# Will this change to a Trainium2 kernel pass its check?

The kernel runs 4 model parts in a row (deberta, vae, musicgen, opt350) on the 8 cores of one Trainium2 chip. It is written with Tile and Bass and kept as a source tree under src/, which a build step joins into one file. The check builds it, runs it in the instruction-level simulator with the race detector on, and compares the outputs with a reference. The source before the change passes.

## The change

~~~diff
--- a/src/common/norms.py
+++ b/src/common/norms.py
@@ -25,27 +25,27 @@
         if k:
             each(k - 1)
     each(2 * n - 1)
-def few_columns(kit, v, vb, mean, rstd, out, gain, bias, eps, key):
+def few_columns(kit, ps, scratch, out, gain, bias, eps, key):
     nc = kit.nc
-    _, tiles, cols = v.shape
+    vb, c, mean, rstd = scratch
+    _, tiles, cols = ps.shape
     size = tiles * P
     spread = lambda t: t.unsqueeze(1).to_broadcast([P, tiles, cols])
     wide = lambda t: t.unsqueeze(2).to_broadcast([P, tiles, cols])
-    sums = []
-    for i in range(2):
-        if sums:
-            nc.vector.tensor_scalar_mul(mean, sums[0][:], 1.0 / size)
-            nc.vector.tensor_sub(v, v, spread(mean))
-            nc.vector.tensor_mul(vb, v, v)
-        else:
-            nc.vector.tensor_copy(vb, v)
-        sums.append(kit.bank(key, [P, cols], i=i))
+    def add_up(i):
+        total = kit.bank(key, [P, cols], i=i)
         for k in range(tiles):
-            nc.tensor.matmul(sums[-1][:], kit.ones[:], vb[:, k, :], start=k == 0, stop=k == tiles - 1)
-    nc.vector.tensor_mul(v, v, wide(gain))
-    ln_exp(kit, rstd, sums[1][:], 1.0 / size, eps)
-    nc.vector.tensor_mul(v, v, spread(rstd))
-    nc.vector.tensor_add(out, v, wide(bias))
+            nc.tensor.matmul(total[:], kit.ones[:], vb[:, k, :], start=k == 0, stop=k == tiles - 1)
+        return total[:]
+    nc.vector.tensor_copy(vb, ps)
+    nc.vector.tensor_scalar_mul(mean, add_up(0), 1.0 / size)
+    nc.vector.tensor_sub(c, ps, spread(mean))
+    nc.scalar.activation(vb, c, ACT.Square)
+    total = add_up(1)
+    nc.vector.tensor_mul(c, c, wide(gain))
+    ln_exp(kit, rstd, total, 1.0 / size, eps)
+    nc.vector.tensor_mul(c, c, spread(rstd))
+    nc.vector.tensor_add(out, c, wide(bias))
 def ln_exp(kit, out, x, scale, eps):
     a = kit.nc.scalar
     a.activation(out, x, ACT.Ln, bias=kit.eps[:, eps : eps + 1], scale=scale)
--- a/src/deberta/qkv.py
+++ b/src/deberta/qkv.py
@@ -1,5 +1,6 @@
+import concourse.bass as bass
 from src.common import order, warm
-from src.common.kit import ALU, BF16, ds
+from src.common.kit import ALU, BF16
 from src.common.matmul import accumulate
 from src.deberta import biases
 from src.deberta.config import D, KB, KT
@@ -22,7 +23,9 @@
                 self.nc.tensor.transpose(ps[:, k, :], self.kit.state["d_xn"][b][:, k:D:KT], self.kit.ident[:])
             copy = self.nc.scalar.copy if b % 2 else self.nc.vector.tensor_copy
             copy(self.xT[:, :, 128 * b : 128 * b + 128], ps[:])
-            self.nc.vector.tensor_copy(self.xTq[:, :, 64 * b : 64 * b + 64], ps[:, :, ds(self.kit.pid("vector") // 4 * 64, 64)])
+            low = self.xT[:, :, 128 * b : 128 * b + 64]
+            own = bass.AP(low.tensor, low.offset + self.kit.pid("vector") // 4 * 64, low.ap, dep_tracking_offset=low.offset)
+            self.nc.vector.tensor_copy(self.xTq[:, :, 64 * b : 64 * b + 64], own)
             self.turns += 1
     def keys(self, c0, n, w, bias, i):
         ps = self.kit.bank("d.k", [128, n], i=i)
--- a/src/musicgen/ffn.py
+++ b/src/musicgen/ffn.py
@@ -35,7 +35,7 @@
         out = part[:, 4 * half : 4 * half + 4, :].rearrange("p a b -> p (a b)")
         nc.vector.scalar_tensor_tensor(out, x[:, cols], 0.125, ps[:], ALU.mult, ALU.add)
     (st["m_parts"],) = kit.post.scatter("m_part", (part[:], "R p S c -> S p R c"))
-    warm.up(kit, "m.warm", 6, 1)
+    warm.up(kit, "m.warm", 12, 1)
 def finish(kit):
     nc, total = kit.nc, kit.sb("m_sum")
     ps = kit.bank("m.sum", [128, 128])
--- a/src/opt350/attention.py
+++ b/src/opt350/attention.py
@@ -59,24 +59,26 @@
     meanwhile()
     warm.up(kit, "o.warm", 5)
     return mixes
-def layer_norm(kit, i, v, out, gain, bias):
-    scratch = kit.sb("o_ln", copy=i)
-    norms.few_columns(
-        kit, v[:], kit.sb("o_vb", copy=i)[:], scratch[:, 0, :], scratch[:, 1, :], out[:],
-        VECS.span(kit, gain, KT), VECS.span(kit, bias, KT), EPS, "o.ln",
-    )
+def begin(kit, ps, x, row):
+    nc = kit.nc
+    nc.tensor.matmul(ps[:].rearrange("p k c -> p (k c)"), kit.ident[:], x[:].rearrange("p k c -> p (k c)"), start=True, stop=False)
+    for f in range(KT):
+        nc.tensor.matmul(ps[:, f, :], row[0:1, 128 * f : 128 * f + 128], kit.ones[0:1, 0:B], start=False, stop=False)
+def layer_norm(kit, i, ps, out, gain, bias):
+    small = kit.sb("o_ln", copy=i)
+    scratch = (kit.sb("o_vb", copy=i)[:], kit.sb("o_v", copy=i)[:], small[:, 0, :], small[:, 1, :])
+    norms.few_columns(kit, ps[:], scratch, out[:], VECS.span(kit, gain, KT), VECS.span(kit, bias, KT), EPS, "o.ln")
 def run(kit, meanwhile):
     nc, st = kit.nc, kit.state
     queries_and_keys(kit)
     mixes = attend(kit, meanwhile)
-    v, x1 = kit.sb("o_v"), kit.sb("o_x1")
-    nc.vector.tensor_add(v[:], st["o_xT"][:], VECS.span(kit, "b_o", KT).unsqueeze(2).to_broadcast([128, KT, B]))
-    ps = kit.bank("o.wo", [128, KT, B])
+    x1 = st["o_x1"] = kit.sb("o_x1")
+    ps, mms = kit.bank("o.wo", [128, KT, B]), []
+    begin(kit, ps, st["o_xT"], st["o_bo"])
     for f in range(KT):
-        mms = accumulate(nc, ps[:, f, :], ((st["o_wo"][:, k, 128 * f : 128 * f + 128], mixes[:, k, :]) for k in range(KT)))
-        if f == 0:
-            kit.mark("o_mix", mms[0])
-    nc.vector.tensor_add(v[:], v[:], ps[:])
-    layer_norm(kit, 0, v, x1, "g_a", "b_a")
-    st["o_x1"] = x1
+        for k in range(KT):
+            w = st["o_wo"][:, k, 128 * f : 128 * f + 128]
+            mms.append(nc.tensor.matmul(ps[:, f, :], w, mixes[:, k, :], start=False, stop=f == k == KT - 1))
+    kit.mark("o_mix", mms[0])
+    layer_norm(kit, 0, ps, x1, "g_a", "b_a")
 
--- a/src/opt350/ffn.py
+++ b/src/opt350/ffn.py
@@ -1,7 +1,7 @@
 from src.common import warm
 from src.common.kit import BF16
 from src.common.matmul import accumulate
-from src.opt350.attention import layer_norm
+from src.opt350.attention import begin, layer_norm
 from src.opt350.config import B, D, FT, KT
 from src.opt350.plan import VECS
 def run(kit):
@@ -19,15 +19,14 @@
     part = kit.sb("o_part")
     nc.vector.tensor_copy(part[:], ps[:])
     (parts,) = kit.post.gather("o_part", (part[:], "R p k c -> S p R k c"))
-    warm.up(kit, "o.warm", 10, 1)
-    v = kit.sb("o_v", copy=1)
-    base = kit.sb("o_v", copy=0)
-    nc.vector.tensor_add(base[:], x1[:], VECS.span(kit, "b_down", KT).unsqueeze(2).to_broadcast([128, KT, B]))
     ps = kit.bank("o.sum", [128, KT, B])
-    accumulate(nc, ps[:], ((kit.ident[:], parts[:, r]) for r in range(8)))
-    nc.vector.tensor_add(v[:], ps[:], base[:])
+    begin(kit, ps, x1, st["o_bdown"])
+    warm.up(kit, "o.warm", 9, 1)
+    flat = ps[:].rearrange("p k c -> p (k c)")
+    for r in range(8):
+        nc.tensor.matmul(flat, kit.ident[:], parts[:, r].rearrange("p k c -> p (k c)"), start=False, stop=r == 7)
     y3T = kit.sb("o_y3T")
-    layer_norm(kit, 1, v, y3T, "g_m", "b_m")
+    layer_norm(kit, 1, ps, y3T, "g_m", "b_m")
     ps = kit.bank("o.y3", [B, D], BF16)
     for k in range(KT):
         nc.tensor.transpose(ps[:, 128 * k : 128 * k + 128], y3T[:, k, :], kit.ident[:])
--- a/src/opt350/load.py
+++ b/src/opt350/load.py
@@ -12,7 +12,7 @@
     return parts
 VECTORS = [vectors(VECS)]
 EARLY = [Load("o_K", cache_parts("opt350_k_past")), Load("o_V", cache_parts("opt350_v_past"))]
-FIRST = [tiles("o_w" + n, "opt350_w_" + n) for n in ("q", "k", "v")] + [row("o_bv", "opt350_b_v"), tiles("o_wo", "opt350_w_o", 4)]
+FIRST = [tiles("o_w" + n, "opt350_w_" + n) for n in ("q", "k", "v")] + [row("o_bo", "opt350_b_o"), row("o_bdown", "opt350_b_down"), row("o_bv", "opt350_b_v"), tiles("o_wo", "opt350_w_o", 4)]
 LATE = [tiles("o_up", "opt350_w_up"), tiles("o_down", "opt350_w_down")]
 def constants(kit):
     nc = kit.nc
--- a/src/opt350/plan.py
+++ b/src/opt350/plan.py
@@ -3,7 +3,7 @@
 from src.common.vectors import Pack, whole
 from src.opt350.config import B, D, FF, FT, KT
 VECS = Pack("o_vecs", "d_ffn", "end", [whole(k, "opt350_b_" + k, 1) for k in ("q", "k")] + [whole("b_up", "opt350_b_up", FT)] + [
-    whole(k, "opt350_" + k, KT) for k in ("b_o", "g_a", "b_a", "b_down", "g_m", "b_m")])
+    whole(k, "opt350_" + k, KT) for k in ("g_a", "b_a", "g_m", "b_m")])
 BANKS = {
     "o.vecs": (0,), "o.kT": (6, 7, 0), "o.xT": (0,), "o.qkv": (1, 2, 3), "o.s": (4,), "o.pT": (5,), "o.o": (6,), "o.wo": (0,),
     "o.ln": (6, 7), "o.up": (1,), "o.down": (2,), "o.sum": (5,), "o.y3": (3,),
@@ -17,6 +17,8 @@
         Buf("o_up", (KT, FF), BF16, "v_attn", "end"),
         Buf("o_down", (FT, D), BF16, "v_attn", "end"),
         Buf("o_bv", (128,), BF16, "v_c1", "o_qkv"),
+        Buf("o_bo", (D,), BF16, "v_c1", "o_attn"),
+        Buf("o_bdown", (D,), BF16, "v_c1", "end"),
         Buf("o_K", (B, 128), BF16, "d_attn", "m_cross"),
         Buf("o_V", (B, 128), BF16, "d_attn", "o_attn"),
         Buf("o_KT", (B, 129), BF16, "m_self", "o_attn"),
~~~

## Review

The change rewrites the OPT layer norm, adds two bias rows, alters warm counts and reads xT through a hand-made access pattern with dep_tracking_offset. Which files of src/ exist?

~~~text
$ wc -l src/*
    1 src/NAME
  206 src/build.py
   63 src/common/arena.py
   26 src/common/consts.py
   14 src/common/events.py
   63 src/common/exchange.py
   36 src/common/groupnorm.py
   28 src/common/kit.py
    4 src/common/matmul.py
   66 src/common/norms.py
   21 src/common/order.py
   12 src/common/softmax.py
   40 src/common/stream.py
   28 src/common/vectors.py
    5 src/common/warm.py
  132 src/deberta/attention.py
   21 src/deberta/biases.py
   17 src/deberta/config.py
   79 src/deberta/ffn.py
   11 src/deberta/layer.py
   43 src/deberta/load.py
   36 src/deberta/output.py
   56 src/deberta/plan.py
   82 src/deberta/qkv.py
    6 src/main.py
   99 src/musicgen/attention.py
    8 src/musicgen/config.py
   45 src/musicgen/ffn.py
    9 src/musicgen/layer.py
   33 src/musicgen/load.py
   48 src/musicgen/plan.py
   81 src/opt350/attention.py
   10 src/opt350/config.py
   36 src/opt350/ffn.py
   33 src/opt350/load.py
   44 src/opt350/plan.py
   70 src/schedule.py
   88 src/vae/attention.py
    5 src/vae/config.py
   86 src/vae/conv.py
   13 src/vae/layer.py
   33 src/vae/load.py
   49 src/vae/plan.py
 1886 total
~~~

The listing named 42 Python files, build.py among them, with OPT, DeBERTa and MusicGen in folders of their own. Where does src/opt350/plan.py place buffers o_v, o_vb, o_ln and the banks, and what are their shapes and lifetimes?

~~~text
$ cat -n src/opt350/plan.py | sed -n '1,44p'
1	from src.common.arena import Buf
2	from src.common.kit import BF16, F32
3	from src.common.vectors import Pack, whole
4	from src.opt350.config import B, D, FF, FT, KT
5	VECS = Pack("o_vecs", "d_ffn", "end", [whole(k, "opt350_b_" + k, 1) for k in ("q", "k")] + [whole("b_up", "opt350_b_up", FT)] + [
6	    whole(k, "opt350_" + k, KT) for k in ("b_o", "g_a", "b_a", "b_down", "g_m", "b_m")])
7	BANKS = {
8	    "o.vecs": (0,), "o.kT": (6, 7, 0), "o.xT": (0,), "o.qkv": (1, 2, 3), "o.s": (4,), "o.pT": (5,), "o.o": (6,), "o.wo": (0,),
9	    "o.ln": (6, 7), "o.up": (1,), "o.down": (2,), "o.sum": (5,), "o.y3": (3,),
10	    "o.warm": (1, 4),
11	}
12	def bufs():
13	    cols = (KT, B)
14	    return VECS.bufs() + [
15	        *(Buf("o_w" + n, (KT, 128), BF16, "v_c1", "o_qkv") for n in ("q", "k", "v")),
16	        Buf("o_wo", (KT, D), BF16, "v_c1", "o_attn"),
17	        Buf("o_up", (KT, FF), BF16, "v_attn", "end"),
18	        Buf("o_down", (FT, D), BF16, "v_attn", "end"),
19	        Buf("o_bv", (128,), BF16, "v_c1", "o_qkv"),
20	        Buf("o_K", (B, 128), BF16, "d_attn", "m_cross"),
21	        Buf("o_V", (B, 128), BF16, "d_attn", "o_attn"),
22	        Buf("o_KT", (B, 129), BF16, "m_self", "o_attn"),
23	        Buf("o_Q", (B, 64), BF16, "d_load", "o_attn"),
24	        Buf("o_vs", (128,), BF16, "d_load", "o_attn"),
25	        Buf("o_diag", (B, 2), BF16, "d_load", "o_attn"),
26	        Buf("o_new", (B, 2), BF16, "o_attn", "o_attn"),
27	        Buf("o_xT", cols, BF16, "o_qkv", "end"),
28	        Buf("o_P", (129,), BF16, "o_attn", "o_attn"),
29	        Buf("o_PT", (64,), BF16, "o_attn", "o_attn"),
30	        Buf("o_st", (4,), F32, "o_attn", "o_attn"),
31	        Buf("o_pn", (1,), F32, "o_attn", "o_attn"),
32	        Buf("o_mixT", (B,), BF16, "o_attn", "o_attn"),
33	        Buf("o_mixes", (8, B), BF16, "m_ffn", "o_attn"),
34	        Buf("o_v", cols, F32, "o_attn", "end", copies=2),
35	        Buf("o_vb", cols, BF16, "o_attn", "end", copies=2),
36	        Buf("o_ln", (2, B), F32, "o_attn", "end", copies=2),
37	        Buf("o_x1", cols, BF16, "o_attn", "end"),
38	        Buf("o_hf", (FT, B), F32, "o_attn", "end"),
39	        Buf("o_hid", (FT, B), BF16, "o_attn", "end"),
40	        Buf("o_part", cols, BF16, "o_attn", "end"),
41	        Buf("o_parts", (8, *cols), BF16, "o_attn", "end"),
42	        Buf("o_y3T", cols, BF16, "end", "end"),
43	        Buf("o_y3", (D,), BF16, "end", "end"),
44	    ]
~~~

The listing gave src/common/arena.py 63 lines. How are the buffers placed, and how does a lifetime guard the bytes?

~~~text
$ cat -n src/common/arena.py | sed -n '1,63p'
1	from dataclasses import dataclass
2	from concourse import mybir
3	import concourse.bass as bass
4	from src.common.kit import P
5	LIMIT = 207 * 1024
6	ALIGN = 64
7	BANK = 2048
8	@dataclass
9	class Buf:
10	    name: str
11	    shape: tuple
12	    dtype: object
13	    first: str
14	    last: str
15	    copies: int = 1
16	    offset: int = -1
17	    def bytes(self):
18	        n = mybir.dt.size(self.dtype)
19	        for d in self.shape:
20	            n *= d
21	        return -(-n // ALIGN) * ALIGN
22	def _first_fit(bufs, at):
23	    placed, offsets = [], {}
24	    for b in bufs:
25	        lo, hi, need = at[b.first], at[b.last], b.bytes() * b.copies
26	        assert lo <= hi, b.name
27	        busy = sorted((offsets[o.name], offsets[o.name] + o.bytes() * o.copies) for o in placed if at[o.first] <= hi and at[o.last] >= lo)
28	        off = 0
29	        for s, e in busy:
30	            if off + need <= s:
31	                break
32	            off = max(off, e)
33	        offsets[b.name] = off
34	        placed.append(b)
35	    return max(offsets[b.name] + b.bytes() * b.copies for b in bufs), offsets
36	def plan(bufs, stages):
37	    at = {s: i for i, s in enumerate(stages)}
38	    size, span = (lambda b: b.bytes() * b.copies), (lambda b: at[b.last] - at[b.first])
39	    keys = [lambda b: (-size(b), at[b.first]), lambda b: (-span(b), -size(b)), lambda b: -size(b) * (1 + span(b)), lambda b: (at[b.first], -size(b))]
40	    top, offsets = min((_first_fit(sorted(bufs, key=k), at) for k in keys), key=lambda r: r[0])
41	    assert top <= LIMIT, f"SBUF plan needs {top} bytes of {LIMIT}"
42	    for b in bufs:
43	        b.offset = offsets[b.name]
44	    return {b.name: b for b in bufs}
45	class Arena:
46	    def __init__(self, tc, sb_pool, ps_pool, table, banks):
47	        self.tc, self.sb_pool, self.ps_pool, self.table, self.banks = tc, sb_pool, ps_pool, table, banks
48	        self.count = 0
49	    def sb(self, name, copy=0, shape=None, dtype=None):
50	        b = self.table[name]
51	        assert copy < b.copies
52	        self.count += 1
53	        return self.sb_pool.tile(
54	            [P, *(shape or b.shape)], dtype or b.dtype, name=f"{name}_{self.count}", offset=b.offset + copy * b.bytes()
55	        )
56	    def bank(self, key, i, shape, dtype):
57	        self.count += 1
58	        return self.ps_pool.tile(list(shape), dtype, name=f"{key}_{self.count}", offset=self.banks[key][i] * BANK)
59	def pools(tc):
60	    return (
61	        tc.tile_pool(name="sb", bufs=1),
62	        tc.tile_pool(name="ps", bufs=1, space=bass.MemoryType.PSUM),
63	    )
~~~

The function plan of src/common/arena.py places by first fit over stages, up to LIMIT 207 * 1024, and o_bo and o_bdown are (D,) BF16 from v_c1. Two hazards to open: the SBUF total, and the reuse of bytes. How does src/schedule.py order stages and loads?

~~~text
$ cat -n src/schedule.py | sed -n '1,70p'
1	from src.common import arena, consts, norms, order, stream
2	from src.common.exchange import Land, Post
3	from src.deberta import config as d_config, layer as d_layer, load as d_load, output as d_output, plan as d_plan
4	from src.musicgen import config as m_config, ffn as m_ffn, layer as m_layer, load as m_load, plan as m_plan
5	from src.opt350 import attention as o_attention, config as o_config, ffn as o_ffn, load as o_load, plan as o_plan
6	from src.vae import config as v_config, conv as v_conv, layer as v_layer, load as v_load, plan as v_plan
7	STAGES = [
8	    "d_load", "d_qkv", "d_attn", "d_mix", "d_ffn", "d_out", "v_c1", "v_c2", "v_qkv", "v_attn", "v_out",
9	    "m_self", "m_cross", "m_ffn", "o_qkv", "o_attn", "end",
10	]
11	MEETINGS = [
12	    ("d_mix", [Land("d_recv")]),
13	    *((f"v_gn{i}", [Land("v_all", i, (8, 4, 4))]) for i in (0, 1)),
14	    ("v_gn2", [Land("v_all", 2, (8, 4, 2)), Land("v_xs")]),
15	    ("y0", ()),
16	    ("m_odd", [Land("m_odd", rows=64)]),
17	    ("m_mix0", [Land("m_mixes", 0)]),
18	    ("m_mix1", [Land("m_mixes", 1)]),
19	    ("y1", ()),
20	    ("m_rows", [Land("m_rows")]),
21	    ("m_part", [Land("m_parts")]),
22	    ("o_mix", [Land("o_mixes")]),
23	    ("m_sum", [Land("m_y2")]),
24	    ("o_part", [Land("o_parts")]),
25	]
26	def shard_spec():
27	    return {**d_config.SHARDS, **v_config.SHARDS, **m_config.SHARDS, **o_config.SHARDS}
28	def run(kit):
29	    bufs = consts.bufs(STAGES[0], STAGES[-1]) + d_plan.bufs() + v_plan.bufs() + m_plan.bufs() + o_plan.bufs()
30	    table = arena.plan(bufs, STAGES)
31	    banks = {**d_plan.BANKS, **v_plan.BANKS, **m_plan.BANKS, **o_plan.BANKS}
32	    sb_pool, ps_pool = arena.pools(kit.tc)
33	    with sb_pool as sb, ps_pool as ps:
34	        kit.arena = arena.Arena(kit.tc, sb, ps, table, banks)
35	        consts.build(kit)
36	        norms.table(kit)
37	        loads = d_load.LOADS + v_load.EARLY + o_load.EARLY + v_load.LOADS + m_load.LOADS + o_load.VECTORS + o_load.FIRST + m_load.LATE + o_load.LATE
38	        kit.stream = stream.Stream(kit, loads)
39	        d_layer.start(kit)
40	        constants(kit)
41	        with order.by_hand(kit):
42	            kit.post = Post(kit, MEETINGS)
43	            d_layer.run(kit, lambda k: v_conv.take(kit, k))
44	            v_plan.VECS.turn(kit, "v.vecs")
45	            v_layer.run(kit, lambda: while_second_norm(kit), [("o_bv", "v_gn0"), ("o_wo", "v_gn1")])
46	            d_output.send(kit, kit.marks["v_s"])
47	            m_layer.hand_over(kit, lambda: m_load.memory(kit))
48	            fills = [while_self_gathers, after_self, while_cross_gathers, after_cross]
49	            m_layer.run(kit, [lambda f=f: f(kit) for f in fills])
50	            o_attention.take_rows(kit)
51	            d_output.store(kit, kit.marks["o_in"])
52	            o_attention.run(kit, lambda: m_ffn.finish(kit))
53	            v_layer.store(kit, kit.marks["o_mix"])
54	            o_ffn.run(kit)
55	def constants(kit):
56	    v_load.constants(kit)
57	    m_load.constants(kit)
58	    o_load.constants(kit)
59	def while_second_norm(kit):
60	    d_output.rows(kit)
61	    m_plan.VECS.turn(kit, "m.vecs")
62	def while_self_gathers(kit):
63	    kit.stream.issue("m_wco", gate=kit.marks["m_in"])
64	    o_load.turn_keys(kit)
65	def after_self(kit):
66	    kit.stream.issue("o_down", gate=kit.marks["m_mix0"])
67	def while_cross_gathers(kit):
68	    o_plan.VECS.turn(kit, "o.vecs")
69	def after_cross(kit):
70	    v_layer.send(kit, kit.marks["m_mix1"])
~~~

src/schedule.py line 45 passes ("o_bv", "v_gn0") and ("o_wo", "v_gn1") to the VAE layer, and line 37 lists FIRST in order. Hazard: the new rows o_bo and o_bdown before o_bv change what the stream issues. How does src/common/stream.py issue and gate loads?

~~~text
$ cat -n src/common/stream.py | sed -n '1,40p'
1	from src.common import order
2	class Load:
3	    def __init__(self, buf, parts, key=None):
4	        self.buf, self.parts, self.key = buf, parts, key or buf
5	def tiles(buf, name, k=None):
6	    def parts(ins):
7	        src = ins[name][:, :].rearrange("(k p) n -> p k n", p=128)
8	        step = k or src.shape[1]
9	        return [((slice(None), slice(a, a + step)), src[:, a : a + step]) for a in range(0, src.shape[1], step)]
10	    return Load(buf, parts)
11	def row(buf, name):
12	    return Load(buf, lambda ins: [((slice(0, 1), slice(None)), ins[name][:].rearrange("(a c) -> a c", a=1))])
13	def vectors(pack):
14	    return Load(pack.name + "_rows", pack.parts)
15	RING = 12
16	class Stream:
17	    def __init__(self, kit, loads):
18	        self.kit, self.todo, self.last = kit, list(loads), None
19	        self.sems, self.count = [kit.tc.alloc_semaphore(f"stream{i}") for i in range(RING)], 0
20	    def issue(self, upto, gate=None):
21	        n = [l.key for l in self.todo].index(upto) + 1
22	        for load in self.todo[:n]:
23	            self._load(load, gate)
24	            gate = None
25	        self.todo = self.todo[n:]
26	    def _load(self, load, gate):
27	        kit = self.kit
28	        t = kit.state[load.key] = kit.sb(load.buf)
29	        sem, done = self.sems[self.count % RING], {}
30	        self.count += 1
31	        with kit.tc.tile_critical(name="load_" + load.key, done=done) as section:
32	            parts = load.parts(kit.ins)
33	            for at, src in parts:
34	                kit.nc.sync.dma_start(out=t[at], in_=src).then_inc(sem, 16)
35	            done[(sem, 16 * len(parts))] = [t]
36	        order.after(kit, section, gate, "stream gate")
37	        self.put(section)
38	    def put(self, dma):
39	        order.behind(self.kit, dma, self.last, "stream order")
40	        self.last = dma
~~~

Stream uses semaphores count % 12 (RING), so two new loads shift the semaphore of each later load. Hazard: two loads in flight on one semaphore. Where do the docs speak of done and tile_critical?

~~~text
$ grep -rnE 'tile_critical|dep_tracking_offset|done=' docs
(library or docs, not printed)
~~~

Hazard: the AP in DeBERTa passes dep_tracking_offset, which may narrow the tracked read to the first 64 columns. Where does lib/concourse define and use dep_tracking_offset?

~~~text
$ grep -rnE 'dep_tracking_offset|dep_tracking' lib/concourse
(library or docs, not printed)
~~~

The hits in the docs include lines of docs/trainium-docs/programming-models/02-tile.md from 118 to 160 on critical sections and done=; the search in lib/concourse found lib/concourse/ap.pyi line 24 on dep_tracking_offset. What does 02-tile.md say about sharing a semaphore and what is waited for?

~~~text
$ cat -n docs/trainium-docs/programming-models/02-tile.md | sed -n '116,165p'
(library or docs, not printed)
~~~

The docs say that done= counts a semaphore until the context closes and that an increment waits for the previous section's count. lib/concourse/ap.pyi line 24 holds dep_tracking_offset as a field, and line 33 as an argument. What does its text say about which range Tile tracks for a register offset?

~~~text
$ cat -n lib/concourse/ap.pyi | sed -n '1,75p'
(library or docs, not printed)
~~~

How is the transposed x built and who writes and reads xT and xTq in src/deberta/qkv.py?

~~~text
$ cat -n src/deberta/qkv.py | sed -n '1,80p'
1	from src.common import order, warm
2	from src.common.kit import ALU, BF16, ds
3	from src.common.matmul import accumulate
4	from src.deberta import biases
5	from src.deberta.config import D, KB, KT
6	class Projections:
7	    def __init__(self, kit):
8	        self.kit, self.nc, st = kit, kit.nc, kit.state
9	        self.wq, self.wk, self.wv = st["d_wq"], st["d_wk"], st["d_wv"]
10	        self.xT, self.xTq, self.QT, self.QT2, self.KT, self.V = (kit.sb("d_" + n) for n in ("xT", "xTq", "QT", "QT2", "KT", "V"))
11	        st.update(d_QT=self.QT, d_QT2=self.QT2, d_KT=self.KT, d_V=self.V)
12	        self.turns = 0
13	    def pairs_of_heads(self):
14	        self.wk10, self.wq22 = (self.kit.sb("d_w2", copy=i) for i in range(2))
15	        for at, src in ((0, 64), (64, 0)):
16	            self.nc.vector.tensor_copy(self.wk10[:, :, at : at + 64], self.wk[:, :, src : src + 64])
17	            self.nc.vector.tensor_copy(self.wq22[:, :, at : at + 64], self.wq[:, :, 128:192])
18	    def turn(self, blocks):
19	        for b in blocks:
20	            ps = self.kit.bank("d.xT", [128, KT, 128], BF16, self.turns % 3)
21	            for k in range(KT):
22	                self.nc.tensor.transpose(ps[:, k, :], self.kit.state["d_xn"][b][:, k:D:KT], self.kit.ident[:])
23	            copy = self.nc.scalar.copy if b % 2 else self.nc.vector.tensor_copy
24	            copy(self.xT[:, :, 128 * b : 128 * b + 128], ps[:])
25	            self.nc.vector.tensor_copy(self.xTq[:, :, 64 * b : 64 * b + 64], ps[:, :, ds(self.kit.pid("vector") // 4 * 64, 64)])
26	            self.turns += 1
27	    def keys(self, c0, n, w, bias, i):
28	        ps = self.kit.bank("d.k", [128, n], i=i)
29	        accumulate(self.nc, ps[:], ((w[:, k, 0:128], self.xT[:, k, c0 : c0 + n]) for k in range(KT)))
30	        self.nc.scalar.add(self.KT[:, 0, c0 : c0 + n], ps[:], biases.column(self.kit, bias))
31	    def keys_third(self):
32	        w = self.wk[:, :, 128:192]
33	        ps = [self.kit.bank("d.k", [128, 512], i=i) for i in range(2)]
34	        for k in range(KT):
35	            for i in range(2):
36	                out = ps[i][64 * i : 64 * i + 64, :]
37	                self.nc.tensor.matmul(out, w[:, k, :], self.xT[:, k, 512 * i : 512 * i + 512], start=k == 0, stop=k == KT - 1)
38	        bias = biases.column(self.kit, "k2")
39	        for i in range(2):
40	            rows = slice(64 * i, 64 * i + 64)
41	            self.nc.scalar.add(self.KT[rows, 1, 512 * i : 512 * i + 512], ps[i][rows, :], bias[rows, :])
42	        ps = self.kit.bank("d.k", [128, 256])
43	        accumulate(self.nc, ps[0:64, :], ((w[:, k, :], self.xT[:, k, 1024:1280]) for k in range(KT)))
44	        self.nc.scalar.add(self.KT[0:64, 1, 1024:1280], ps[0:64, :], bias[0:64, :])
45	    def queries(self, t, w, bias):
46	        for i, (c0, n) in enumerate(((0, 128), (128, 512))):
47	            ps = self.kit.bank("d.q", [128, n], i=i)
48	            accumulate(self.nc, ps[:], ((w[:, k, 0:128], self.xTq[:, k, c0 : c0 + n]) for k in range(KT)))
49	            self.nc.vector.tensor_scalar(self.QT[:, t, c0 : c0 + n], ps[:], biases.column(self.kit, bias), 0.125, ALU.add, ALU.mult)
50	    def swap(self):
51	        for to, src in ((0, 64), (64, 0)):
52	            self.nc.vector.tensor_copy(self.QT2[to : to + 64, :], self.QT[src : src + 64, 0, :])
53	    def values(self, blocks):
54	        for b in blocks:
55	            ps = self.kit.bank("d.v", [128, 192], i=b % 2)
56	            accumulate(self.nc, ps[:], ((self.xT[:, k, 128 * b : 128 * b + 128], self.wv[:, k, :]) for k in range(KT)))
57	            (self.nc.scalar.copy if b % 2 else self.nc.vector.tensor_copy)(self.V[:, b, :], ps[:])
58	def own_rows_T(kit):
59	    nc, xo = kit.nc, kit.state["d_xo"]
60	    xoT = kit.state["d_xoT"] = kit.sb("d_xoT")
61	    for hf in range(2):
62	        ps = kit.bank("d.v", [128, KT, 80], BF16, hf)
63	        for k in range(KT):
64	            nc.tensor.transpose(ps[:, k, :], xo[0:80, hf, 128 * k : 128 * k + 128], kit.ident[0:80, 0:80])
65	        nc.vector.tensor_copy(xoT[:, :, 80 * hf : 80 * hf + 80], ps[:])
66	def run(kit):
67	    p = Projections(kit)
68	    with order.by_hand(kit, "pe", "dve", "act"):
69	        kit.pid("vector")
70	        warm.up(kit, "d.q", 9)
71	        p.turn(range(KB))
72	        p.pairs_of_heads()
73	        biases.turn(kit)
74	        p.keys(0, 512, p.wk, "k01", 0)
75	        p.keys(512, 512, p.wk10, "k10", 1)
76	        p.keys(1024, 256, p.wk, "k01", 0)
77	        p.queries(0, p.wq, "q01")
78	        p.swap()
79	        p.values(range(KB))
80	        p.queries(1, p.wq22, "q2")
~~~

xT block b comes from one copy at qkv.py line 24 that covers the tracked columns. What do queries_and_keys and attend in src/opt350/attention.py place and in what order on the engines?

~~~text
$ cat -n src/opt350/attention.py | sed -n '1,80p'
1	from src.common import norms, softmax, warm
2	from src.common.kit import ALU, BF16, F32
3	from src.common.matmul import accumulate
4	from src.opt350.config import B, EPS, KT, PAST
5	from src.opt350.plan import VECS
6	def take_rows(kit):
7	    nc, rows = kit.nc, kit.state["m_rows"]
8	    ps = kit.bank("o.xT", [128, KT, B])
9	    mms = accumulate(nc, ps[:], ((kit.ident[:], rows[:, r]) for r in range(8)))
10	    kit.mark("o_in", mms[0])
11	    xT = kit.state["o_xT"] = kit.sb("o_xT")
12	    nc.vector.tensor_add(xT[:], ps[:], kit.state["m_xq"][:])
13	def queries_and_keys(kit):
14	    nc, st = kit.nc, kit.state
15	    xT, Q, KTt = (st[n] for n in ("o_xT", "o_Q", "o_KT"))
16	    ps = {}
17	    for i, n in enumerate("qk"):
18	        ps[n] = kit.bank("o.qkv", [128, B], i=i)
19	        accumulate(nc, ps[n][:], ((st["o_w" + n][:, k, :], xT[:, k, :]) for k in range(KT)))
20	    flat = Q[:].rearrange("p b c -> p (b c)")
21	    for h in range(2):
22	        r = slice(64 * h, 64 * h + 64)
23	        out = flat[r, 32 * h : 32 * h + 65 * (B - 1) + 1 : 65]
24	        nc.vector.tensor_scalar(out, ps["q"][r, :], VECS.column(kit, "q")[r, :], 0.125, ALU.add, ALU.mult)
25	    nc.vector.tensor_scalar_add(KTt[:, :, PAST], ps["k"][:], VECS.column(kit, "k"))
26	def values(kit):
27	    nc, st = kit.nc, kit.state
28	    xT, vs = st["o_xT"], st["o_vs"]
29	    ps = kit.bank("o.qkv", [B, 128], i=2)
30	    pairs = [(xT[:, k, :], st["o_wv"][:, k, :]) for k in range(KT)]
31	    accumulate(nc, ps[:], [(kit.ones[0:1, 0:B], st["o_bv"][0:1, :])] + pairs)
32	    nc.scalar.copy(vs[0:B, 0:64], ps[:, 0:64])
33	    nc.scalar.copy(vs[32 : 32 + B, 64:128], ps[:, 64:128])
34	def attend(kit, meanwhile):
35	    nc, st = kit.nc, kit.state
36	    s = kit.bank("o.s", [64, PAST + 1])
37	    accumulate(nc, s[:], ((st["o_Q"][:, b, :], st["o_KT"][:, b, :]) for b in range(B)))
38	    prob, sm = kit.sb("o_P"), kit.sb("o_st")
39	    softmax.peak(kit, s[:], prob[0:64, :], sm)
40	    values(kit)
41	    softmax.divide(kit, prob[0:64, :], sm, nc.vector)
42	    ps = kit.bank("o.pT", [128, 64], BF16)
43	    nc.tensor.transpose(ps[:], prob[0:64, 0:PAST], kit.ident[0:64, 0:64])
44	    pn, new = kit.sb("o_pn"), kit.sb("o_new")
45	    nc.vector.tensor_copy(pn[0:64, :], prob[0:64, PAST : PAST + 1])
46	    nc.vector.tensor_scalar_mul(new[0:64], st["o_diag"][0:64], pn[0:64, :])
47	    PT = kit.sb("o_PT")
48	    nc.vector.tensor_copy(PT[:], ps[:])
49	    o = kit.bank("o.o", [128, B, 2])
50	    nc.tensor.matmul(o[:].rearrange("p b h -> p (b h)"), st["o_vs"][0:64, :], new[0:64].rearrange("p b h -> p (b h)"), start=True, stop=False)
51	    two = PT[:].rearrange("p (h b) -> p b h", h=2)
52	    for b in range(B):
53	        nc.tensor.matmul(o[:, b, :], st["o_V"][:, b, :], two[:, b, :], start=False, stop=b == B - 1)
54	    mixT = kit.sb("o_mixT")
55	    for h in range(2):
56	        r = slice(64 * h, 64 * h + 64)
57	        nc.vector.tensor_copy(mixT[r, :], o[r, :, h])
58	    (mixes,) = kit.post.gather("o_mix", (mixT[:], "R p c -> S p R c"))
59	    meanwhile()
60	    warm.up(kit, "o.warm", 5)
61	    return mixes
62	def layer_norm(kit, i, v, out, gain, bias):
63	    scratch = kit.sb("o_ln", copy=i)
64	    norms.few_columns(
65	        kit, v[:], kit.sb("o_vb", copy=i)[:], scratch[:, 0, :], scratch[:, 1, :], out[:],
66	        VECS.span(kit, gain, KT), VECS.span(kit, bias, KT), EPS, "o.ln",
67	    )
68	def run(kit, meanwhile):
69	    nc, st = kit.nc, kit.state
70	    queries_and_keys(kit)
71	    mixes = attend(kit, meanwhile)
72	    v, x1 = kit.sb("o_v"), kit.sb("o_x1")
73	    nc.vector.tensor_add(v[:], st["o_xT"][:], VECS.span(kit, "b_o", KT).unsqueeze(2).to_broadcast([128, KT, B]))
74	    ps = kit.bank("o.wo", [128, KT, B])
75	    for f in range(KT):
76	        mms = accumulate(nc, ps[:, f, :], ((st["o_wo"][:, k, 128 * f : 128 * f + 128], mixes[:, k, :]) for k in range(KT)))
77	        if f == 0:
78	            kit.mark("o_mix", mms[0])
79	    nc.vector.tensor_add(v[:], v[:], ps[:])
80	    layer_norm(kit, 0, v, x1, "g_a", "b_a")
~~~

Line 50 with line 53 of attention.py already starts a bank whole and stops a slice, the pattern of the new o.wo group. Open hazards: SBUF total, semaphore of the rows, the norm. What does src/common/norms.py use and call?

~~~text
$ cat -n src/common/norms.py | sed -n '1,66p'
1	from src.common.kit import ACT, ALU, P
2	def columns(kit, ps, scratch, out, gain, bias, eps, key, each=lambda k: None):
3	    nc = kit.nc
4	    vb, c, sq, mean, rstd = (t[:] for t in scratch)
5	    n, cols = ps[0].shape[1], ps[0].shape[2]
6	    at = [slice(0, n), slice(n, 2 * n)]
7	    spread = lambda t: t.unsqueeze(1).to_broadcast([P, n, cols])
8	    def add_up(total, x, half):
9	        for k in range(n * half, n * half + n):
10	            nc.tensor.matmul(total[:], kit.ones[:], x[:, k, :], start=k == 0, stop=k == 2 * n - 1)
11	    total = kit.bank(key, [P, cols])
12	    for half, copy in enumerate((nc.vector.tensor_copy, nc.scalar.copy)):
13	        copy(vb[:, at[half], :], ps[half])
14	        add_up(total, vb, half)
15	    nc.vector.tensor_scalar_mul(mean, total[:], 1.0 / (2 * n * P))
16	    total = kit.bank(key, [P, cols], i=1)
17	    for half in range(2):
18	        nc.vector.tensor_sub(c[:, at[half], :], ps[half], spread(mean))
19	        nc.scalar.activation(sq[:, at[half], :], c[:, at[half], :], ACT.Square)
20	        add_up(total, sq, half)
21	    ln_exp(kit, rstd, total[:], 1.0 / (2 * n * P), eps)
22	    for k in range(2 * n):
23	        nc.vector.scalar_tensor_tensor(c[:, k, :], c[:, k, :], gain(k), rstd, ALU.mult, ALU.mult)
24	        nc.scalar.add(out(k), c[:, k, :], bias(k))
25	        if k:
26	            each(k - 1)
27	    each(2 * n - 1)
28	def few_columns(kit, v, vb, mean, rstd, out, gain, bias, eps, key):
29	    nc = kit.nc
30	    _, tiles, cols = v.shape
31	    size = tiles * P
32	    spread = lambda t: t.unsqueeze(1).to_broadcast([P, tiles, cols])
33	    wide = lambda t: t.unsqueeze(2).to_broadcast([P, tiles, cols])
34	    sums = []
35	    for i in range(2):
36	        if sums:
37	            nc.vector.tensor_scalar_mul(mean, sums[0][:], 1.0 / size)
38	            nc.vector.tensor_sub(v, v, spread(mean))
39	            nc.vector.tensor_mul(vb, v, v)
40	        else:
41	            nc.vector.tensor_copy(vb, v)
42	        sums.append(kit.bank(key, [P, cols], i=i))
43	        for k in range(tiles):
44	            nc.tensor.matmul(sums[-1][:], kit.ones[:], vb[:, k, :], start=k == 0, stop=k == tiles - 1)
45	    nc.vector.tensor_mul(v, v, wide(gain))
46	    ln_exp(kit, rstd, sums[1][:], 1.0 / size, eps)
47	    nc.vector.tensor_mul(v, v, spread(rstd))
48	    nc.vector.tensor_add(out, v, wide(bias))
49	def ln_exp(kit, out, x, scale, eps):
50	    a = kit.nc.scalar
51	    a.activation(out, x, ACT.Ln, bias=kit.eps[:, eps : eps + 1], scale=scale)
52	    a.activation(out, out, ACT.Exp, scale=-0.5)
53	def table(kit):
54	    kit.nc.scalar.preload_act_table_set("natural_log_exp_and_others")
55	def rows(kit, x, out, st, eps, minus_half):
56	    nc = kit.nc
57	    width = x.shape[1]
58	    parts = width // 512
59	    for i in range(parts):
60	        nc.vector.bn_stats(st[:, 8 + 6 * i : 14 + 6 * i], x[:, 512 * i : 512 * i + 512])
61	    nc.vector.bn_aggr(st[:, 0:2], st[:, 8 : 8 + 6 * parts])
62	    nc.vector.tensor_scalar_add(st[:, 2:3], st[:, 1:2], eps)
63	    nc.gpsimd.tensor_tensor(st[:, 2:3], st[:, 2:3], minus_half, ALU.pow)
64	    for i in range(parts):
65	        half = slice(512 * i, 512 * i + 512)
66	        nc.vector.tensor_scalar(out[:, half], x[:, half], st[:, 0:1], st[:, 2:3], ALU.subtract, ALU.mult)
~~~

The lowering of the register offset on the DVE and the exact SBUF top stay open. What does the check print for the changed kernel?

## Verdict

1. The change copies xTq from xT in SBUF, adds bias rows o_bo and o_bdown, adds these two biases on the PE, and normalises from PSUM.
2. xTq: one copy (qkv.py line 24) writes all 128 columns of block b. The tracked read, its first 64, overlaps that write, so odd blocks wait for ACT; core groups reading the other 64 read bytes of the same write. The lowering of this register offset was not read; likely sound.
3. PSUM groups: start covers the whole tile; stop covers one slice in o.wo and the whole tile in o.sum. attention.py lines 50 to 53 already stop on a slice and pass. o.ln (6, 7) is apart from o.wo (0) and o.sum (5).
4. vb and c cross between DVE, ACT and PE on pool tiles outside sections, where Tile likely adds the waits; norms.columns uses Square alike.
5. Stream: two loads shift the ring of 12. 02-tile.md line 157 makes an increment wait for the previous section's count, which is always an earlier load, so no cycle.
6. SBUF: two (D,) BF16 rows from v_c1 on. LIMIT is 207 * 1024; the exact top was not computed, so this is the weightiest open risk, likely within the limit.
7. Bias rows lie in partition 0, multiplied by ones; the result likely matches.

Forecast: passes.

## The check

~~~text
tile_stack_deberta_vae_musicgen_opt350.py: 41 modules, 1728 lines
Relative error of output 0 in the simulator: 3.256e-03
Relative error of output 1 in the simulator: 4.112e-03
Relative error of output 2 in the simulator: 4.833e-03
Relative error of output 3 in the simulator: 1.130e-02
1 passed
~~~

## What the pass rests on

The check passed, with relative errors of 3.256e-03, 4.112e-03, 4.833e-03 and 1.130e-02, so the register offset and the SBUF plan work. What dep_tracking_offset does for this read has not been tested by a run. If the read of an odd block in src/deberta/qkv.py is tracked at block 0 instead, does DVE still wait for the ACT copy of that block?

In src/deberta/qkv.py the DVE copy into xTq reads xT at a register offset, and dep_tracking_offset=low.offset places the tracked read in block b, where it overlaps the copy by which ACT fills each odd block. Tile derives the wait of DVE on ACT from this overlap. Tracked at offset 0 of the tile instead, the read meets just block 0, which DVE wrote itself. The bytes that are read stay the same. DVE should then reach block 1 while its transposes are still running on the PE, and read bytes of xT that ACT has not written.

~~~diff
--- a/src/deberta/qkv.py
+++ b/src/deberta/qkv.py
@@ -24,7 +24,7 @@
             copy = self.nc.scalar.copy if b % 2 else self.nc.vector.tensor_copy
             copy(self.xT[:, :, 128 * b : 128 * b + 128], ps[:])
             low = self.xT[:, :, 128 * b : 128 * b + 64]
-            own = bass.AP(low.tensor, low.offset + self.kit.pid("vector") // 4 * 64, low.ap, dep_tracking_offset=low.offset)
+            own = bass.AP(low.tensor, low.offset + self.kit.pid("vector") // 4 * 64, low.ap, dep_tracking_offset=self.xT[:, :, 0:64].offset)
             self.nc.vector.tensor_copy(self.xTq[:, :, 64 * b : 64 * b + 64], own)
             self.turns += 1
     def keys(self, c0, n, w, bias, i):
~~~

The build likely accepts the kernel. The simulator likely stops at the DVE copy of block 1 with a bad read, reported as uninitialized bytes of d_xT; a RaceCondition between ACT and DVE on d_xT is the less likely report.

~~~text
tile_stack_deberta_vae_musicgen_opt350.py: 41 modules, 1728 lines
E   concourse.bass_interp.WorkerFailure: Worker process crashed during simulation: 1 (exit code 1), 2 (exit code 1), 3 (exit code 1), 4 (exit code 1), 5 (exit code 1), 6 (exit code 1), 7 (exit code 1), 8 (exit code 1)
E   Worker 1 raised RuntimeError: Attempt to read data for sbuf tensor d_xT_29_219 (id: 34) accessed memory that's uninitialized [len(self.mem_ids) = 218]
E   caused by RuntimeError: in instruction I-256: OpDebugInfo(OpDebugInfoData { op_name: None, tensorizer_id: None, filename: Some("tile_stack_deberta_vae_musicgen_opt350.py"), lineno: Some(754), bass_funcname: Some("deberta_qkv__Projections.turn"), kernel_name: Some("test_tile_stack_deberta_vae_musicgen_opt350:timed_kernel"), 
E   (The other workers' errors are in this exception's `raised`, and on stderr.)
1 failed
~~~

## Why

In src/deberta/qkv.py the changed DVE copy into xTq reads xT at a register offset. lib/concourse/ap.pyi says that dependency tracking places such an AP, given a static base, at dep_tracking_offset in place of its offset. Here that is low.offset, so the tracked columns 128b to 128b+63 overlap the one copy that writes block b, made by ACT for odd b. With only the tracked place moved to block 0, worker 1 reported uninitialized memory of d_xT in Projections.turn; the error names no block. The runs do not isolate the bias loads, the SBUF plan or the OPT norm.

In these runs the xTq copy held when it took block b from its own tile ps, or from xT tracked within block b, and failed when it read xT with every block tracked at block 0.

Read before the verdict: src/opt350/plan.py:1-44, src/common/arena.py:1-63, src/schedule.py:1-70, src/common/stream.py:1-40, docs/trainium-docs/programming-models/02-tile.md:116-165, lib/concourse/ap.pyi:1-75, src/deberta/qkv.py:1-80, src/opt350/attention.py:1-80, src/common/norms.py:1-66.
